# Will this change to a Trainium2 kernel pass its check?

The kernel runs 3 model parts in a row (llama1b, internvit, internlm) on the 8 cores of one Trainium2 chip. It is written with Tile and Bass and kept as a source tree under src/, which a build step joins into one file. The check builds it, runs it in the instruction-level simulator with the race detector on, and compares the outputs with a reference. The source before the change passes.

## The change

~~~diff
--- a/src/common/ping.py
+++ /dev/null
@@ -1,21 +0,0 @@
-from concourse.replica_groups import get_cc_xor_peer_info
-from src.common.lanes import Gate
-def ping(e, order):
-    e.ping_n = getattr(e, "ping_n", 0) + 1
-    e.pings = {r: Gate(e.tc, f"ping{e.ping_n}_{r}", []) for r in range(1, 8)}
-    if not hasattr(e, "ping_said"):
-        e.ping_said = Gate(e.tc, "pingsaid", [])
-    for r in e.pings:
-        e.pings[r].raise_by(1)
-    g = e.nc.gpsimd
-    for arm in g.switch_core_id(n=512):
-        rank = arm.logical % 8
-        to = get_cc_xor_peer_info(arm.logical, rank, node_id_4=arm.node_id_4)
-        if rank:
-            g.remote_sem_update(e.pings[rank].sem, e.ping_said.sem, pid=to.peer_pid, routing_id=to.peer_routing_id, dma_engine_mask=to.peer_dma_mask & -to.peer_dma_mask)
-            g.wait_ge(e.ping_said.sem, 1)
-    for arm in e.nc.sync.switch_core_id(n=512):
-        if arm.logical % 8 == 0:
-            for r in order:
-                e.nc.sync.wait_ge(e.pings[r].sem, e.pings[r].count)
-
--- a/src/common/stream.py
+++ b/src/common/stream.py
@@ -2,7 +2,7 @@
 class Stream:
     def __init__(self, e, tensors, now):
         self.e, self.tensors, self.gates = e, tensors, {}
-        self.queue, self.free, self.slot_of, self.mark, self.n = [], [(s, ()) for s in range(now)], {}, {}, 0
+        self.queue, self.free, self.slot_of, self.mark, self.n = [], [(s, (), e.sp) for s in range(now)], {}, {}, 0
         self.touched = set()
     def want(self, *loads):
         self.queue += loads
@@ -11,9 +11,9 @@
         e = self.e
         while self.queue and self.free:
             key, parts = self.queue.pop(0)
-            s, marks = self.free.pop(0)
+            s, marks, lane = self.free.pop(0)
             self.n += 1
-            e.sp.wait(*marks)
+            lane.wait(*marks)
             if self.n > SHARING or s not in self.gates:
                 self.gates[s] = e.gate(f"load{self.n:02d}", [self.tensors[s]])
             gate = self.gates[s]
@@ -21,18 +21,18 @@
             for i, (out, src) in enumerate(parts(self.tensors[s])):
                 if i and key == "w_q":
                     gate = e.gate(f"load{self.n:02d}b", [self.tensors[s]])
-                e.nc.sync.dma_start(out=out, in_=src, **how).then_inc(gate.sem, 16)
+                lane.eng.dma_start(out=out, in_=src, **how).then_inc(gate.sem, 16)
                 self.mark[key] = self.mark[key, i] = gate.raise_by(16)
             self.slot_of[key] = s
             self.touched.add(s)
     def tensor(self, key):
         self.touched.add(self.slot_of[key])
         return self.tensors[self.slot_of[key]]
-    def release(self, key, *marks):
-        self.free.append((self.slot_of[key], marks))
+    def release(self, key, *marks, lane=None):
+        self.free.append((self.slot_of[key], marks, lane or self.e.sp))
         self.feed()
     def join(self, slot, *marks):
-        self.free.append((slot, marks))
+        self.free.append((slot, marks, self.e.sp))
         self.feed()
 def view(slot, shape, at=0):
     n = 1
--- a/src/internlm/fold.py
+++ b/src/internlm/fold.py
@@ -18,6 +18,6 @@
         scaled = act.mark(nc.scalar.activation(out=w1[:, k, :], in_=w1[:, k, :], func=AF.Copy, scale=g[:, at : at + 1]))
         dve.wait(scaled)
         e.at["fold3", c, b] = dve.mark(nc.vector.scalar_tensor_tensor(out=w1[:, k, :], in0=w2[:, k, :], scalar=g[:, 8 + at : 9 + at], in1=w1[:, k, :], op0=OP.mult, op1=OP.add))
-def release(e, c, b, *marks):
-    e.stream.release(("w3", ("gate", "up")[c], 2 + b), e.at["fold3", c, b], *marks)
+def release(e, c, b, lane):
+    e.stream.release(("w3", ("gate", "up")[c], 2 + b), e.at["fold3", c, b], lane=lane)
 
--- a/src/orders.py
+++ b/src/orders.py
@@ -2,11 +2,11 @@
     F0 N0 w5 y0 w2 P0 f0 z0 F1 k0 R0 f1 Q1 h0 H0 F2 R1 f2 S0 h1 Q2 D0 H1 R2 M0 S1 D1 T0 t0 Q3 h2 H2 M1 V0 R3 S2 X0 h3 D2 T1 t1 Q4 M2
     V1 H3 R4 W0 X1 T2 t2 h4 W1 V2 S3 X2 H4 D3 W2 S4 D4 q5 M3 k5 R5 T3 t3 h5 A0 H5 M4 C0 V3 E0 T4 B0 t4 X3 S5 D5 V4 W3 M5 X4 T5 t5
     W4 V5 a0 X5 c0 W5 b0 d0 p0 G1"""
-HIDDEN = "g2 g3 u2 p2 u3 p3 A1 C1 E1 g4 B1 g5 u4 p4 u5 p5 g6 g7 u6 p6 u7 p7 I0 I1 I2 I3 I4 I5 I6 s0 s1 I7"
-HAND_OVER = "L1 s2 L2 s3 L3 s4 L4 s5 L5 a0 n0 R0 p0 r2 a1 n1 r3 r4 p1 b0"
-LAYER2 = "r5 Q0 R3 Q1"
+HIDDEN = "g2 g3 u2 p2 u3 p3 A1 C1 E1 g4 B1 g5 u4 p4 u5 p5 g6 g7 u6 p6 u7 p7 I0 I1 I2 I3 I4 I5 I6 I7"
+HAND_OVER = "L1 L2 L3 L4 L5 a0 n0 R0 p0 r2 a1 n1 r3 r4 p1 b0"
+LAYER2 = "r5 Q0 s0 s1 R3 s2 Q1"
 LAYER2B = """
     [ S0 D0 S1 v0 D1 c40 M0 c41 T0 S2 D2 M1 c42 T1 S3 D3 V0 M2 c43 T2 S4 D4 V1 X0 M3 c44 T3 V2 X1 W0 M4 V3 c45 T4 X2 W1 X3 c46 V4 W2
-    W3 X4 c47 W4 Y0 Y1 r8 e0 N0 r9 c52 c53 P0 s6 r12 s7 c54 c55 ] U0 G0 b1 U1 U2 U3 Z0 y0 G1 z0 Y2 b2"""
+    W3 X4 c47 W4 Y0 Y1 r8 e0 N0 r9 c52 c53 P0 s3 r12 s4 s5 c54 c55 ] U0 G0 b1 s6 s7 U1 U2 U3 Z0 y0 G1 z0 Y2 b2"""
 LAST = "G2 G3 G4 K0 K1 Z1 b3 K2 Z2 b4 K3 J0 J1 O0 b5 O1 b6"
 
--- a/src/steps.py
+++ b/src/steps.py
@@ -1,5 +1,4 @@
 from src.common import consts, rank0, vectors, warm
-from src.common.ping import ping
 from src.internlm import down as lm_down
 from src.internlm import fold as lm_fold
 from src.internlm import front as lm_front
@@ -36,8 +35,6 @@
     e.stream.want(*held[:n])
     del held[:n]
 def after_early(e, step, pid, held):
-    if step in ():
-        ping(e, {"R0": [1, 2, 3, 4, 5, 6, 7], "R5": [7, 6, 5, 4, 3, 2, 1], "B0": [4, 5, 6, 7, 1, 2, 3], "B1": [3, 2, 1, 7, 6, 5, 4]}[step])
     if step == "k0":
         consts.picker(e)
     elif step == "F2":
@@ -54,7 +51,7 @@
     elif step == "A0":
         more(e, held, 1, e.at["o2", "got"])
     elif step == "B0":
-        more(e, held, 1, e.at["h0", "got"])
+        more(e, held, 2, e.at["h0", "got"])
         middle.load(e, pid, 1)
     elif step == "B1":
         more(e, held, len(held), e.at["h1", "got"])
@@ -63,7 +60,7 @@
         e.pool.wait(e.stream.mark["w_up", 2])
         attention.send(e, 4)
         attention.send(e, 5)
-        more(e, held, 4, e.at["o5", "got"])
+        more(e, held, 3, e.at["o5", "got"])
         through = [lane.last() for lane in (e.pe, e.act, e.dve, e.pool)]
         e.stream.join(12, *through)
         e.stream.join(13, *through)
@@ -75,8 +72,6 @@
         iv_fold.load(e, 1, [e.at["fold", 0]])
     elif step == "I5":
         iv_fold.run(e, 1)
-    elif step == "s1":
-        lm_fold.release(e, 0, 0)
     elif step == "I7":
         e.at["hTB free"] = e.pe.last()
         e.nc.scalar.preload_act_table_set(LN_EXP)
@@ -91,12 +86,11 @@
     halves = {"R": f"r{2 * int(step[1:]) + 1}"}.get(step[0], step)
     if halves in SENDS:
         SENDS[halves](e)
-    if step in ("L2",):
-        ping(e, {"L2": [1, 2, 3, 4, 5, 6, 7], "L5": [7, 6, 5, 4, 3, 2, 1], "W4": [4, 5, 6, 7, 1, 2, 3], "P0": [3, 2, 1, 7, 6, 5, 4]}[step])
     if step in TABLES:
         e.nc.scalar.preload_act_table_set(TABLES[step])
-    if step == "s3":
-        lm_fold.release(e, 0, 1)
+    if step == "U3":
+        for b in range(2):
+            lm_fold.release(e, 0, b, lane=e.act)
     elif step == "N0":
         e.exchange.credit("part2 free", [e.arena.h3Tb[:]], [e.at[o, "sent"] for o in ("o20", "o21", "o22", "o23", "o24")])
     elif step == "L2":
~~~

## Review

The change removes ping, moves steps s0 to s7 in src/orders.py, and lets Stream loads run on another lane. What does the first part of src/steps.py do around the changed steps?

~~~text
$ cat -n src/steps.py | sed -n '1,80p'
1	from src.common import consts, rank0, vectors, warm
2	from src.common.ping import ping
3	from src.internlm import down as lm_down
4	from src.internlm import fold as lm_fold
5	from src.internlm import front as lm_front
6	from src.internlm import tail as lm_tail
7	from src.internlm import up as lm_up
8	from src.internvit import attention as iv_attention
9	from src.internvit import down as iv_down
10	from src.internvit import fold as iv_fold
11	from src.internvit import front as iv_front
12	from src.internvit import middle as iv_middle
13	from src.internvit import project as iv_project
14	from src.internvit import tail as iv_tail
15	from src.internvit import up as iv_up
16	from src.llama import attention, early, front, hidden, middle, rotary, tail
17	EARLY = {
18	    "N": early.norm, "P": early.spread, "F": front.columns, "f": front.factors, "Q": front.project, "q": front.queries, "y": front.queries_first, "z": front.queries_last, "k": front.keys_values, "R": rotary.products,
19	    "h": rotary.sums, "H": rotary.heads, "S": attention.scores, "D": attention.maxima, "J": attention.maxima_first, "K": attention.maxima_last,
20	    "M": attention.max_rows, "T": attention.weights, "t": attention.mask, "V": attention.values, "X": attention.columns, "W": attention.output,
21	    "A": middle.residual, "C": middle.factors, "E": middle.scale, "B": middle.spread, "G": lambda e, j: hidden.run(e, 0, j), "I": lambda e, j: hidden.run(e, 1, j),
22	    "g": lambda e, j: hidden.gate(e, 0, j), "u": lambda e, j: hidden.up(e, 0, j), "p": lambda e, j: hidden.multiply(e, 0, j), "w": warm.keep,
23	    "a": lambda e, j: hidden.part(e, 0, j, "gate", range(8)), "b": lambda e, j: hidden.part(e, 0, j, "gate", range(8, 16)),
24	    "c": lambda e, j: hidden.part(e, 0, j, "up", range(8)), "d": lambda e, j: hidden.part(e, 0, j, "up", range(8, 16)), "s": lm_fold.run,
25	}
26	LATE = {
27	    "L": tail.left, "a": tail.sum_left, "n": iv_front.norm, "p": iv_front.spread, "R": lambda e, i: (tail.right(e, 2 * i), tail.right(e, 2 * i + 1)), "r": tail.right, "c": tail.right_piece, "Y": tail.sum_right,
28	    "Q": iv_project.run, "v": iv_project.value_rows, "S": iv_attention.scores, "D": iv_attention.maxima, "M": iv_attention.max_rows,
29	    "T": iv_attention.weights, "V": iv_attention.values, "X": iv_attention.columns, "W": iv_attention.output,
30	    "e": iv_middle.early, "N": iv_middle.norm, "P": iv_middle.spread, "U": iv_up.run, "G": iv_down.run, "Z": iv_tail.run,
31	    "b": rank0.part, "w": warm.keep, "s": lm_fold.run, "y": lm_front.norm, "z": lm_front.spread, "K": lm_up.run, "J": lm_down.run, "O": lm_tail.run,
32	}
33	EXP, LN_EXP, GELU = "exp_and_others", "natural_log_exp_and_others", "gelu_apprx_tanh_and_others"
34	def more(e, held, n, *marks):
35	    e.sp.wait(*marks)
36	    e.stream.want(*held[:n])
37	    del held[:n]
38	def after_early(e, step, pid, held):
39	    if step in ():
40	        ping(e, {"R0": [1, 2, 3, 4, 5, 6, 7], "R5": [7, 6, 5, 4, 3, 2, 1], "B0": [4, 5, 6, 7, 1, 2, 3], "B1": [3, 2, 1, 7, 6, 5, 4]}[step])
41	    if step == "k0":
42	        consts.picker(e)
43	    elif step == "F2":
44	        rotary.load(e, 3, 6, e.nc.sync)
45	        vectors.load_biases(e)
46	        vectors.load_gains(e, [n for n in vectors.GAINS if n != "llama1b_g_a"], e.nc.sync)
47	        more(e, held, 1, e.at["hE", "got"])
48	        middle.load(e, pid, 0)
49	        more(e, held, 2)
50	    elif step == "Q2":
51	        consts.bias_rows(e)
52	    elif step == "W0":
53	        vectors.turn_biases(e)
54	    elif step == "A0":
55	        more(e, held, 1, e.at["o2", "got"])
56	    elif step == "B0":
57	        more(e, held, 1, e.at["h0", "got"])
58	        middle.load(e, pid, 1)
59	    elif step == "B1":
60	        more(e, held, len(held), e.at["h1", "got"])
61	    elif step == "W5":
62	        attention.send(e, 3)
63	        e.pool.wait(e.stream.mark["w_up", 2])
64	        attention.send(e, 4)
65	        attention.send(e, 5)
66	        more(e, held, 4, e.at["o5", "got"])
67	        through = [lane.last() for lane in (e.pe, e.act, e.dve, e.pool)]
68	        e.stream.join(12, *through)
69	        e.stream.join(13, *through)
70	    elif step == "I0":
71	        tail.clear(e)
72	        iv_fold.load(e, 0, [e.at["columns", 1]])
73	    elif step == "I3":
74	        iv_fold.run(e, 0)
75	        iv_fold.load(e, 1, [e.at["fold", 0]])
76	    elif step == "I5":
77	        iv_fold.run(e, 1)
78	    elif step == "s1":
79	        lm_fold.release(e, 0, 0)
80	    elif step == "I7":
~~~

The first part of src/steps.py is shown. What does the rest of the file do at s3 and the later steps?

~~~text
$ cat -n src/steps.py | sed -n '81,160p'
81	        e.at["hTB free"] = e.pe.last()
82	        e.nc.scalar.preload_act_table_set(LN_EXP)
83	SENDS = {
84	    "L2": lambda e: tail.send_left(e, 0), "L4": lambda e: tail.send_left(e, 1), "L5": lambda e: tail.send_left(e, 2),
85	    "b0": lambda e: tail.send_right(e, 0, 2), "r7": lambda e: tail.send_right(e, 2, 4), "r9": lambda e: tail.send_right(e, 4, 5),
86	    **{f"W{u}": lambda e, u=u: iv_attention.send(e, u, u + 1) for u in range(5)},
87	    "G0": lambda e: (iv_down.send(e, 0, 1), tail.send_right(e, 5, 7)), "G2": lambda e: iv_down.send(e, 1, 3), "G4": lambda e: iv_down.send(e, 3, 5),
88	}
89	TABLES = {"N0": GELU}
90	def after_late(e, step):
91	    halves = {"R": f"r{2 * int(step[1:]) + 1}"}.get(step[0], step)
92	    if halves in SENDS:
93	        SENDS[halves](e)
94	    if step in ("L2",):
95	        ping(e, {"L2": [1, 2, 3, 4, 5, 6, 7], "L5": [7, 6, 5, 4, 3, 2, 1], "W4": [4, 5, 6, 7, 1, 2, 3], "P0": [3, 2, 1, 7, 6, 5, 4]}[step])
96	    if step in TABLES:
97	        e.nc.scalar.preload_act_table_set(TABLES[step])
98	    if step == "s3":
99	        lm_fold.release(e, 0, 1)
100	    elif step == "N0":
101	        e.exchange.credit("part2 free", [e.arena.h3Tb[:]], [e.at[o, "sent"] for o in ("o20", "o21", "o22", "o23", "o24")])
102	    elif step == "L2":
103	        iv_front.ones(e)
104	        iv_fold.biases(e)
105	    elif step == "p1":
106	        for q in range(2):
107	            e.stream.release(("w_down", q), e.at["down"], e.at["h21", "got"])
108	    elif step == "Q1":
109	        e.stream.release("w2_qkv", e.at["qkv2", 1])
110	    elif step == "c55":
111	        e.exchange.credit("hid free", [t[:] for t in (e.arena.h4T, e.arena.recv4a, e.arena.recv4b, e.arena.y4)], [e.at["down"]])
112	    elif step == "b2":
113	        lm_down.residual(e)
114	def run_early(e, order, pid, held):
115	    for step in order.split():
116	        EARLY[step[0]](e, int(step[1]))
117	        after_early(e, step, pid, held)
118	def run_late(e, order):
119	    for step in order.split():
120	        if step in "[]":
121	            e.kept = e.banks.keep(1 if step == "[" else 0)
122	            continue
123	        LATE[step[0]](e, int(step[1:]))
124	        after_late(e, step)
~~~

src/steps.py showed run_early and run_late and the two old releases at s1 and s3; the diff shows the new ones at U3. What does the whole of src/internlm/fold.py read, write and wait on?

~~~text
$ cat -n src/internlm/fold.py | sed -n '1,40p'
1	from src.common import vectors
2	from src.common.names import AF, OP
3	from src.common.stream import view
4	def gains(e):
5	    if "g3" not in e.at:
6	        e.dve.wait(e.at["internlm_g_m"])
7	        e.at["g3"] = e.dve.mark(e.dve.copy(e.arena.small2[:, 40:56], vectors.gain(e, "internlm_g_m")))
8	    return e.arena.small2[:, 40:56]
9	def run(e, i):
10	    nc, act, dve, g = e.nc, e.act, e.dve, gains(e)
11	    c, b, h = i // 4, i // 2 % 2, i % 2
12	    key = lambda a: ("w3", ("gate", "up")[c], 2 * a + b)
13	    w1, w2 = (view(e.stream.tensor(key(a)), [4, 1024]) for a in range(2))
14	    act.wait(e.at["g3"], e.stream.mark[key(0)])
15	    dve.wait(e.stream.mark[key(1)])
16	    for k in (2 * h, 2 * h + 1):
17	        at = 4 * b + k
18	        scaled = act.mark(nc.scalar.activation(out=w1[:, k, :], in_=w1[:, k, :], func=AF.Copy, scale=g[:, at : at + 1]))
19	        dve.wait(scaled)
20	        e.at["fold3", c, b] = dve.mark(nc.vector.scalar_tensor_tensor(out=w1[:, k, :], in0=w2[:, k, :], scalar=g[:, 8 + at : 9 + at], in1=w1[:, k, :], op0=OP.mult, op1=OP.add))
21	def release(e, c, b, *marks):
22	    e.stream.release(("w3", ("gate", "up")[c], 2 + b), e.at["fold3", c, b], *marks)
~~~

src/steps.py showed calls of release and join, and the diff of src/common/stream.py shows that both call feed. What does src/common/stream.py do with each free slot, its gate and its waits, including lines outside the change?

~~~text
$ cat -n src/common/stream.py | sed -n '1,60p'
1	SHARING = 26
2	class Stream:
3	    def __init__(self, e, tensors, now):
4	        self.e, self.tensors, self.gates = e, tensors, {}
5	        self.queue, self.free, self.slot_of, self.mark, self.n = [], [(s, ()) for s in range(now)], {}, {}, 0
6	        self.touched = set()
7	    def want(self, *loads):
8	        self.queue += loads
9	        self.feed()
10	    def feed(self):
11	        e = self.e
12	        while self.queue and self.free:
13	            key, parts = self.queue.pop(0)
14	            s, marks = self.free.pop(0)
15	            self.n += 1
16	            e.sp.wait(*marks)
17	            if self.n > SHARING or s not in self.gates:
18	                self.gates[s] = e.gate(f"load{self.n:02d}", [self.tensors[s]])
19	            gate = self.gates[s]
20	            how = {} if key[0] == "x" or key in ("w_q", "w_kv", "w_o") else dict(max_dma_last_dim=2048)
21	            for i, (out, src) in enumerate(parts(self.tensors[s])):
22	                if i and key == "w_q":
23	                    gate = e.gate(f"load{self.n:02d}b", [self.tensors[s]])
24	                e.nc.sync.dma_start(out=out, in_=src, **how).then_inc(gate.sem, 16)
25	                self.mark[key] = self.mark[key, i] = gate.raise_by(16)
26	            self.slot_of[key] = s
27	            self.touched.add(s)
28	    def tensor(self, key):
29	        self.touched.add(self.slot_of[key])
30	        return self.tensors[self.slot_of[key]]
31	    def release(self, key, *marks):
32	        self.free.append((self.slot_of[key], marks))
33	        self.feed()
34	    def join(self, slot, *marks):
35	        self.free.append((slot, marks))
36	        self.feed()
37	def view(slot, shape, at=0):
38	    n = 1
39	    for s in shape:
40	        n *= s
41	    names = "abcd"[: len(shape)]
42	    return slot[:, at : at + n].rearrange(f"p ({' '.join(names)}) -> p {' '.join(names)}", **dict(zip(names, shape)))
43	def features(w, k):
44	    return w.rearrange("(p k) n -> p k n", k=k)
45	def blocks(w):
46	    return w.rearrange("(k p) n -> p k n", p=128)
~~~

src/steps.py showed release calls in three steps of run_late. Which lines of src/ use the stream, its release, join, want, mark, touched or tensor?

~~~text
$ grep -rnE 'stream|\bheld\b|Stream|\.touched' src
src/llama/tail.py:2:from src.common.stream import view
src/llama/tail.py:9:    w = view(e.stream.tensor(("w_down", q)), [8, 512])
src/llama/tail.py:10:    return [(e.arena.hid[:, j, 128 * t : 128 * t + 128], w[:, j, :], e.stream.mark["w_down", q]) for j in range(8)]
src/llama/front.py:2:from src.common.stream import view
src/llama/front.py:10:    x, ss = e.stream.tensor(("x", t))[:, 0:WIDTH], a.small[:, t : t + 1]
src/llama/front.py:11:    act.wait(e.stream.mark["x", t])
src/llama/front.py:17:        e.stream.release(("x", t), e.at["x turned", t], e.at["squared", t])
src/llama/front.py:20:    x, loaded = e.stream.tensor(("x", t))[:, 0:WIDTH], e.stream.mark["x", t]
src/llama/front.py:39:    pe, wq = e.pe, view(e.stream.tensor("w_q"), [16, 256])
src/llama/front.py:44:        pe.wait(ready, e.stream.mark["w_q", k // 8])
src/llama/front.py:52:    b, wkv = e.at["q", t], view(e.stream.tensor("w_kv"), [2, 16, 64])
src/llama/front.py:53:    pe.wait(e.stream.mark["w_kv"])
src/llama/front.py:58:        e.stream.release("w_q", e.at["qkv", t])
src/llama/front.py:59:        e.stream.release("w_kv", e.at["qkv", t])
src/llama/front.py:61:            e.stream.join(slot, e.at["qkv", t])
src/llama/early.py:29:    loaded = e.stream.mark["w_kv"]
src/llama/plan.py:1:from src.common.stream import blocks, features, view
src/llama/attention.py:2:from src.common.stream import view
src/llama/attention.py:26:    mix.output(e, C, t, view(e.stream.tensor("w_o"), [2, 2048]), part, [e.stream.mark["w_o"]], [e.at[f"o{t - 3}" if t > 2 else "hE", "sent"]])
src/llama/attention.py:28:        e.stream.release("w_o", e.at["1part", t, "pe"])
src/llama/middle.py:56:    loaded = [e.stream.mark["w_gate", 6]] if half else []
src/llama/hidden.py:1:from src.common.stream import view
src/llama/hidden.py:5:    w = view(e.stream.tensor(key), [16, 256])
src/llama/hidden.py:7:    e.pe.wait(e.stream.mark[key])
src/llama/hidden.py:12:        e.stream.release(key, e.at["hidden", c, n][1])
src/internvit/down.py:1:from src.common.stream import view
src/internvit/down.py:7:    w, part = view(e.stream.tensor("w2_down"), [4, 1024]), a.partM[:, SLOT[u], :]
src/internvit/project.py:2:from src.common.stream import view
src/internvit/project.py:8:    w, hT = view(e.stream.tensor("w2_qkv"), [8, 384]), e.arena.h2Tb if half else e.arena.h2Ta
src/internvit/project.py:14:    e.pe.wait(e.stream.mark["w2_qkv"])
src/internvit/plan.py:1:from src.common.stream import blocks, features, view
src/internvit/fold.py:1:from src.common.stream import view
src/internvit/fold.py:18:    dve.wait(*e.at["scale", i], e.stream.mark["w2_down"] if i else None)
src/internvit/fold.py:19:    w, row = view(e.stream.tensor("w2_down"), [4, 1024]) if i else a.wo2[:].unsqueeze(1), a.brow[32 * i : 32 * i + 1, :]
src/internvit/up.py:4:from src.common.stream import view
src/internvit/up.py:6:    return view(e.stream.tensor("w2_up"), [8, 512])
src/internvit/up.py:18:        e.pe.wait(e.at["h30", "got"], e.stream.mark["w2_up"])
src/schedule.py:12:    e.stream.want(loads[0])
src/schedule.py:22:    e.stream.want(*loads[1 : plan.FIRST])
src/schedule.py:31:            held = start(e)
(80 lines in all)
~~~

The stream grep showed src/llama/plan.py among the files that import from it. What does src/llama/plan.py give as load order and parts?

~~~text
$ cat -n src/llama/plan.py | sed -n '1,60p'
1	from src.common.stream import blocks, features, view
2	FIRST = 5
3	def loads(ins):
4	    w = lambda name: ins["llama1b_w_" + name]
5	    x = lambda t: (("x", t), lambda s: [(s[:, 0:2048], ins["llama1b_x"][128 * t : 128 * t + 128, :])])
6	    out = [
7	        x(0),
8	        ("w_q", lambda s: [(view(s, [16, 256])[:, 8 * i : 8 * i + 8], features(w("q")[:, :], 16)[:, 8 * i : 8 * i + 8]) for i in range(2)]),
9	        x(1),
10	        ("w_kv", lambda s: [(view(s, [16, 64], 1024 * i), features(w(c)[:, :], 16)) for i, c in enumerate("kv")]),
11	        x(2),
12	        ("w_o", lambda s: [(view(s, [2, 2048]), blocks(w("o")[:, :]))]),
13	    ]
14	    for c, j in (("gate", 0), ("gate", 2), ("up", 0), ("up", 2), ("gate", 4), ("up", 4), ("gate", 6), ("up", 6)):
15	        out.append((("w_" + c, j), lambda s, c=c, j=j: [(view(s, [16, 256]), features(w(c)[:, 128 * j : 128 * j + 256], 16))]))
16	    down = lambda s, q: [(view(s, [8, 512]), blocks(w("down")[:, 512 * q : 512 * q + 512]))]
17	    return out + [(("w_down", q), lambda s, q=q: down(s, q)) for q in range(4)]
~~~

The stream grep pointed to src/schedule.py lines 12 to 31. How does src/schedule.py run the orders?

~~~text
$ cat -n src/schedule.py | sed -n '1,70p'
1	from concourse import mybir
2	from src import orders, steps
3	from src.common import consts, rank0, vectors, warm
4	from src.common.env import Env
5	from src.common.names import BF
6	from src.common.sections import section
7	from src.internlm import plan as lm_plan
8	from src.internvit import plan as iv_plan
9	from src.llama import early, plan, rotary
10	def start(e):
11	    loads = [*plan.loads(e.ins), *iv_plan.loads(e.ins), *lm_plan.loads(e.ins)]
12	    e.stream.want(loads[0])
13	    vectors.load_gains(e, ["llama1b_g_a"], e.nc.scalar)
14	    rotary.load(e, 0, 3, e.nc.scalar)
15	    early.load(e)
16	    warm.start(e, 12)
17	    e.nc.scalar.preload_act_table_set(steps.EXP)
18	    consts.fill(e)
19	    e.exchange.hello()
20	    consts.fixed(e)
21	    e.sp.wait(e.at["queued"])
22	    e.stream.want(*loads[1 : plan.FIRST])
23	    return loads[plan.FIRST :]
24	def run(tc, ins, outs):
25	    e = Env(tc, ins, outs)
26	    nc = tc.nc
27	    e.y = rank0.buffers(nc, BF)
28	    queues = {mybir.EngineType.SP, mybir.EngineType.Activation}
29	    with tc.manual_schedule(engines=queues):
30	        with section(e, "main", [f"got_{part}" for part in rank0.NAMES]):
31	            held = start(e)
32	            pid = nc.sync.partition_id()
33	            steps.run_early(e, orders.ATTENTION1 + " " + orders.HIDDEN, pid, held)
34	            steps.run_late(e, " ".join((orders.HAND_OVER, orders.LAYER2, orders.LAYER2B, orders.LAST)))
35	            e.sp.wait(e.at["o24", "got"])
36	        for name, _, _ in rank0.PARTS:
37	            rank0.store(e, nc.sync, pid, name)
38	        for side in range(2):
39	            rank0.store_side(e, nc.sync, pid, side)
~~~

The stream grep was cut at 40 of 80 lines and stopped at src/schedule.py. Which lines of src/internlm use the stream, the fold or release?

~~~text
$ grep -rnE 'stream|fold|release|w3|view\(' src/internlm
src/internlm/down.py:2:from src.common.stream import view
src/internlm/down.py:12:        w, banks = view(e.stream.tensor(("w3", "down", q)), [8, 512]), [e.banks.next(e.pe) for _ in places]
src/internlm/down.py:13:        e.pe.wait(e.stream.mark["w3", "down", q])
src/internlm/plan.py:1:from src.common.stream import blocks, view
src/internlm/plan.py:8:            out.append((("w3", c, s), lambda t, src=src: [(view(t, [4, 1024]), src)]))
src/internlm/plan.py:9:    down = lambda t, q: [(view(t, [8, 512]), blocks(w("down")[:, 512 * q : 512 * q + 512]))]
src/internlm/plan.py:10:    return out + [(("w3", "down", q), lambda t, q=q: down(t, q)) for q in range(4)]
src/internlm/fold.py:3:from src.common.stream import view
src/internlm/fold.py:12:    key = lambda a: ("w3", ("gate", "up")[c], 2 * a + b)
src/internlm/fold.py:13:    w1, w2 = (view(e.stream.tensor(key(a)), [4, 1024]) for a in range(2))
src/internlm/fold.py:14:    act.wait(e.at["g3"], e.stream.mark[key(0)])
src/internlm/fold.py:15:    dve.wait(e.stream.mark[key(1)])
src/internlm/fold.py:20:        e.at["fold3", c, b] = dve.mark(nc.vector.scalar_tensor_tensor(out=w1[:, k, :], in0=w2[:, k, :], scalar=g[:, 8 + at : 9 + at], in1=w1[:, k, :], op0=OP.mult, op1=OP.add))
src/internlm/fold.py:21:def release(e, c, b, *marks):
src/internlm/fold.py:22:    e.stream.release(("w3", ("gate", "up")[c], 2 + b), e.at["fold3", c, b], *marks)
src/internlm/up.py:1:from src.common.stream import view
src/internlm/up.py:11:        pairs = [(view(e.stream.tensor(("w3", name, k // 4)), [4, 1024])[:, k % 4, at : at + 128], a.h4T[:, 0:N, 16 * k : 16 * k + 16], e.at["fold3", c, k // 4]) for k in range(8)]
src/internlm/up.py:15:        view3 = lambda x: x.rearrange("p (j n) -> p j n", j=4)
src/internlm/up.py:16:        e.at["hid3", half] = product(e, e.at["up3", 0], e.at["up3", 1], a.silu3[:, half], a.hid3T[:, 4 * half : 4 * half + 4, :], view3)
~~~

src/schedule.py showed iv_plan.loads in use, and the stream grep src/internvit/plan.py as its file. Which loads of the second layer, in which order, enter the queue?

~~~text
$ cat -n src/internvit/plan.py | sed -n '1,40p'
1	from src.common.stream import blocks, features, view
2	def loads(ins):
3	    w = lambda name: ins["internvit_w_" + name][:, :]
4	    qkv = lambda s: [(view(s, [8, 384])[:, :, 128 * i : 128 * i + 128], features(w(c), 8)) for i, c in enumerate("qkv")]
5	    return [
6	        ("w2_qkv", qkv),
7	        ("w2_up", lambda s: [(view(s, [8, 512]), features(w("up"), 8))]),
8	        ("w2_down", lambda s: [(view(s, [4, 1024]), blocks(w("down")))]),
9	    ]
~~~

The grep showed the w3 loads in src/internlm/plan.py at lines 8 to 10. In which order do the w3 keys enter the queue?

~~~text
$ cat -n src/internlm/plan.py | sed -n '1,12p'
1	from src.common.stream import blocks, view
2	def loads(ins):
3	    w = lambda c: ins["internlm_w_" + c]
4	    out = []
5	    for c in ("gate", "up"):
6	        for s in (0, 2, 1, 3):
7	            src = w(c)[1024 * (s // 2) : 1024 * (s // 2) + 1024, :].rearrange("(p b k) n -> p b k n", b=2, k=4)[:, s % 2]
8	            out.append((("w3", c, s), lambda t, src=src: [(view(t, [4, 1024]), src)]))
9	    down = lambda t, q: [(view(t, [8, 512]), blocks(w("down")[:, 512 * q : 512 * q + 512]))]
10	    return out + [(("w3", "down", q), lambda t, q=q: down(t, q)) for q in range(4)]
~~~

The hazards include the ordering lost with ping and the early load of w_gate 4. The stream grep showed the w_down reads at line 9 of src/llama/tail.py. Which right and left steps read w_down 0 and 1, and what does the down mark cover at p1?

~~~text
$ cat -n src/llama/tail.py | sed -n '1,80p'
1	from src.common import rows
2	from src.common.stream import view
3	from src.common.matmul import HALF, chain, share
4	from src.common.names import OP
5	PIECE_PLACE = (("partL", 0), ("partL", 1), ("partR", 0), ("partR", 1), ("partL", 2), ("partL", 0), ("partL", 1))
6	PIECE_SEND = ("r0", "r0", "r2", "r2", "r4", "r5", "r5")
7	LEFT_SENDS = ((0, 2), (2, 4), (4, 5))
8	def pairs_of(e, t, q):
9	    w = view(e.stream.tensor(("w_down", q)), [8, 512])
10	    return [(e.arena.hid[:, j, 128 * t : 128 * t + 128], w[:, j, :], e.stream.mark["w_down", q]) for j in range(8)]
11	def down(e, t, q, dst, free=()):
12	    e.pe.wait(e.at["product", 7 if t < 3 else 15])
13	    e.at["down"], done = share(e, pairs_of(e, t, q), dst, (e.act, e.dve)[q % 2], free, HALF)
14	    return done
15	def left(e, t):
16	    for q in range(2):
17	        e.at["left", t, q] = down(e, t, q, e.arena.partL[:, t - 1, 512 * q : 512 * q + 512])
18	def send_left(e, i):
19	    a, (lo, hi) = e.arena, LEFT_SENDS[i]
20	    e.exchange.send(f"l{i}", a.recvL[:, lo:hi, :], a.partL[:, lo:hi, :], [a.recvL, a.partL], [e.at["left", hi, q] for q in range(2)], **rows.BY_ROWS)
21	def clear(e):
22	    e.pool.wait(e.at["columns", 1])
23	    for lo in (32, 96):
24	        e.pool.settle()
25	        e.at["y0 clear"] = e.pool.mark(e.nc.gpsimd.memset(e.arena.y0[lo : lo + 32, 0:1024], 0.0))
26	    e.pool.settle()
27	def outputs(e, tiles, recv, half, side, ready):
28	    nc, a, dve, b = e.nc, e.arena, e.dve, e.banks.next(e.pe)
29	    row = lambda t: 16 * (t - 3 * half)
30	    (mark,) = rows.gather(e, (b, [(64 * c + row(t), rows.folded(recv(t))[:, :, c, :], ready(t)) for t in tiles for c in range(2)]))
31	    n, p = row(tiles[-1]) + 16, slice(512 * side, 512 * side + 512)
32	    out = rows.folded(a.y0[64 * half : 64 * half + n, 1024 * side : 1024 * side + 1024])
33	    pairs = lambda x: x.rearrange("r (p k) -> r p k", k=8)
34	    dve.wait(mark)
35	    for c in range(2):
36	        rw = slice(64 * c, 64 * c + n)
37	        b.free = dve.mark(nc.vector.tensor_tensor(out=out[:, :, c, :], in0=pairs(b.f[rw, :]), in1=pairs(rows.half_of(a.x1, half)[rw, p]), op=OP.add))
38	    return b.free
39	def sum_left(e, half):
40	    e.dve.wait(e.at["y0 clear"])
41	    e.at["y0", half] = outputs(e, ((1, 2), (3, 4, 5))[half], lambda t: e.arena.recvL[:, t - 1, :], half, 0, lambda t: e.at[f"l{(t - 1) // 2}", "got"])
42	def place(e, n):
43	    i, q = divmod(n, 2)
44	    name, slot = PIECE_PLACE[i]
45	    if i < 4:
46	        free = [e.at["l0", "sent"]] if i < 2 else [e.at["fold", 1]]
47	    else:
48	        free = [e.at["2values", 4]] if i == 4 else [e.at["r0", "sent"]]
49	    return max(i - 1, 0), 2 * min(i, 1) + q, getattr(e.arena, name)[:, slot, 512 * q : 512 * q + 512], free
50	def right(e, n):
51	    t, q, dst, free = place(e, n)
52	    e.at["right", n // 2, n % 2] = down(e, t, q, dst, free)
53	def right_piece(e, k):
54	    n, i = divmod(k, 4)
55	    t, q, dst, free = place(e, n)
56	    bank = e.kept[0] if i else e.banks.take(e.kept[0], e.pe)
57	    e.at["down"] = chain(e, bank.f, pairs_of(e, t, q)[2 * i : 2 * i + 2], start=i == 0, stop=i == 3)
58	    if i == 3:
59	        e.act.wait(e.at["down"], *free)
60	        bank.free = e.at["right", n // 2, n % 2] = e.act.mark(e.act.copy(dst, bank.f, HALF))
61	def send_right(e, lo, hi):
62	    a, (name, s) = e.arena, PIECE_PLACE[lo]
63	    part = getattr(a, name)
64	    after = [e.at["right", hi - 1, q] for q in range(2)] + [e.at["l1", "got"]]
65	    e.exchange.send(f"r{lo}", a.recvR[:, lo:hi, :], part[:, s : s + hi - lo, :], [a.recvR, part], after, **rows.BY_ROWS)
66	def sum_right(e, i):
67	    side = min(i, 1)
68	    e.dve.wait(*e.at["normed2", 0], *e.at["normed2", 1])
69	    e.at["y0 right", i] = outputs(e, ((0,), (0, 1, 2), (3, 4, 5))[i], lambda t: e.arena.recvR[:, t + side, :], i // 2, side, lambda t: e.at[PIECE_SEND[t + side], "got"])
~~~

src/llama/tail.py showed tile 0 of right reading w_down 0 and 1, at R0 before p1. w2_qkv is released at Q1. Does src/internvit/project.py finish every read of it before the mark qkv2, 1?

~~~text
$ cat -n src/internvit/project.py | sed -n '1,50p'
1	from src.common import vectors
2	from src.common.stream import view
3	from src.common.matmul import chain
4	from src.common.names import AF, OP
5	from src.common.turn import turn
6	from src.internvit.config import HALVES, TILES
7	def run(e, half):
8	    w, hT = view(e.stream.tensor("w2_qkv"), [8, 384]), e.arena.h2Tb if half else e.arena.h2Ta
9	    u0, u1 = HALVES[half]
10	    n, per = 128 * (u1 - u0), 16 * (u1 - u0)
11	    pairs = lambda i, ks: [(w[:, k, 128 * i : 128 * i + 128], hT[:, :, per * k : per * (k + 1)]) for k in ks]
12	    groups = [[2], [0], [1]] if half else [[0, 1], [2]]
13	    banks, ks = [e.banks.next(e.pe) for _ in groups], range(8)
14	    e.pe.wait(e.stream.mark["w2_qkv"])
15	    if half:
16	        e.pe.wait(e.at["h21a", "got"])
17	        for b, (i,) in zip(banks, groups):
18	            chain(e, b.f[:, 0:n], pairs(i, range(4)), stop=False)
19	        ks = range(4, 8)
20	    e.pe.wait(e.at[f"h2{half}", "got"])
21	    for b, parts in zip(banks, groups):
22	        for c, i in enumerate(parts):
23	            done = chain(e, b.f[:, c * n : (c + 1) * n], pairs(i, ks), start=not half)
24	        b.free = []
25	        for c, i in enumerate(parts):
26	            src = b.f[:, c * n : (c + 1) * n].rearrange("p (r u i) -> p r u i", r=8, i=16)
27	            b.free += evacuate(e, src, i, u0, u1 - u0, done)
28	    e.at["qkv2", half] = done
29	def evacuate(e, src, i, u0, n, done):
30	    nc, a = e.nc, e.arena
31	    bias = vectors.bias(e, "internvit_b_" + "qkv"[i])
32	    if i < 2:
33	        dst = a.k2T if i else a.q2T
34	        spans = [(e.act, slice(0, 64), dst[0:64, 0]), (e.dve, slice(64, 128), dst[0:64, 1])]
35	    else:
36	        spans = [(e.act, slice(0, 128), a.v2T[:])]
37	    marks = []
38	    for lane, rw, dst in spans:
39	        lane.wait(done, e.at["ones2"])
40	        o = dst[:, 128 * u0 : 128 * (u0 + n)].rearrange("p (u r i) -> p r u i", r=8, i=16)
41	        if lane is e.act:
42	            ins = nc.scalar.activation(out=o, in_=src[rw], func=AF.Identity, bias=bias[rw, :])
43	        else:
44	            ins = nc.vector.tensor_scalar(out=o, in0=src[rw], scalar1=bias[rw, :], scalar2=None, op0=OP.add)
45	        marks.append(lane.mark(ins))
46	    e.at["qkv2", i, u0] = marks
47	    return marks
48	def value_rows(e, _=0):
49	    a, b = e.arena, e.banks.next(e.pe)
50	    e.pe.wait(*e.at["qkv2", 2, 0], *e.at["qkv2", 2, 2])
~~~

src/internvit/project.py showed qkv2, 1 marking the last product on w2_qkv. No hazard opened by the lines read remains.

## Verdict

1. The change moves the fold steps, drops the ping, requests w_gate 4 at B0, and moves two releases to U3 on act.
2. Slots. w_gate 4 still takes the slot of x 0, whose release marks cover its act and pe readers (front.py 17). After the change w3 up 3 takes the slot of w_down 0, down 0 that of w_down 1, down 1 that of w2_qkv. p1 follows L1 to L5 and R0, which read w_down 0 and 1; qkv2, 1 marks the last w2_qkv product.
3. down 2 and 3 overwrite w3 gate 2 and 3. Only dve reads these in fold.py; s1 and s3 precede U3, and act waits for both fold3 marks. down.py waits for each load.
4. Loads after the 26th own their gates, so the Activation DMAs share no count.
5. Deadlock. s6 waits for up 3, loaded at p1 behind the down mark and h21, both earlier in program order. act at U3 waits for older dve work.
6. The ping held rank 0's sync queue and each peer's gpsimd briefly, and peers never waited for rank 0. The weightiest risk, the reassigned slots, is closed for w3 up 3 and down 0 to 3 by steps 2 and 3.

Forecast: passes.

## The check

~~~text
tile_stack_llama1b_internvit_internlm.py: 52 modules, 1624 lines
Relative error of output 0 in the simulator: 4.125e-03
Relative error of output 1 in the simulator: 5.474e-03
Relative error of output 2 in the simulator: 6.657e-03
1 passed
~~~

## What the pass rests on

The check passed with relative errors of 4.125e-03, 5.474e-03 and 6.657e-03. The wait chosen is the one in the release at p1, src/steps.py line 107 before the change. Does the kernel fail once those two marks are gone?

The release at p1 gives the slots of w_down 0 and 1 to w3 up 3 and w3 down 0. Its marks, down and h21 got, make the sync queue wait until the Tensor engine has finished L1 to L5 and R0. Without them the sync queue has waited last for the hidden products of I7, which precede those reads, so the new loads can overwrite w_down 0 and 1 while left and right still read them. The race detector should report a slot written by DMA against a read by the Tensor engine.

~~~diff
--- a/src/steps.py
+++ b/src/steps.py
@@ -98,7 +98,7 @@
         iv_fold.biases(e)
     elif step == "p1":
         for q in range(2):
-            e.stream.release(("w_down", q), e.at["down"], e.at["h21", "got"])
+            e.stream.release(("w_down", q))
     elif step == "Q1":
         e.stream.release("w2_qkv", e.at["qkv2", 1])
     elif step == "c55":
~~~

Data race: the build should succeed and the race detector should stop the run with a RaceCondition on the slot of w_down 0, likely slot3, between the w3 up 3 load on the sync queue and a matmul of a left step.

~~~text
tile_stack_llama1b_internvit_internlm.py: 52 modules, 1624 lines
E   concourse.bass_interp.WorkerRaceCondition: Worker process crashed during simulation: 1 (exit code 1), 2 (exit code 1), 3 (exit code 1), 4 (exit code 1), 5 (exit code 1), 6 (exit code 1), 7 (exit code 1), 8 (exit code 1)
E   Worker 1 raised bass_rust.RaceCondition: Single-core race (core 0)
E   WRITE(timed_kernel/slot3_97) without proper synchronization with prior op READ(timed_kernel/slot3_97) which is PE instruction #1147, but this WRITE is only synchronized with PE instructions through #1114. The current op is SDMA packets on HWDGE queue of SP (qSPDynamicHW) engines 0,1,2,3,4,5,6,7,8,9,10,11,12,13,14,15 (#65 on engine 0).
E   Prior Instruction I-3254 :  PE Matmult wait:S[dve]>=132 out=[dt.float32@banks_set+3072:[[4096, 128], [1, 512]]] in=[dt.bfloat16@timed_kernel/slot3_97_set:[[4096, 128], [1, 512]], dt.bfloat16@timed_kernel/hid_157_set+384:[[6144, 128], [1, 128]]] start_tensor_calc=True stop_tensor_calc=False tile_size=(128, 128) tile_position=(0, 0)  layer=timed_kernel
E   Current Instruction I-3474 :  SP DMACopy out=[dt.bfloat16@timed_kernel/slot3_97_set:[[4096, 128], [1024, 4], [1, 1024]]] in=[dt.bfloat16@internlm_w_up_set+1052672:[[8192, 128], [1024, 4], [1, 1024]]] queue=qSPDynamicHW mode=Copy oob_is_err=True cce_op=AluOpType.bypass single_packet=False ant_dge_precooked=True  update:S[load29]+=16 layer=timed_kernel
E   Prior READ AP: PhysicalAccessPattern(ap=[[4096, 128], [1, 512]], offset=0, dtype=dt.bfloat16, dynamic_ap_info=None, memref='timed_kernel/slot3_97', memsetref='timed_kernel/slot3_97_set', shape_register=None, bass_ap=None)
E   Current WRITE AP: PhysicalAccessPattern(ap=[[4096, 128], [1024, 4], [1, 1024]], offset=0, dtype=dt.bfloat16, dynamic_ap_info=None, memref='timed_kernel/slot3_97', memsetref='timed_kernel/slot3_97_set', shape_register=None, bass_ap=None)
E   Shadow view of prior READ:1212
E   Shadow view of current WRITE:1261
E   Prior Instruction Traceback:
E     File "test_sim_stack_llama1b_internvit_internlm.py", line 1161, in test_tile_stack_llama1b_internvit_internlm
E       _rtest()
E     File "test_sim_stack_llama1b_internvit_internlm.py", line 867, in test_tile_stack_llama1b_internvit_internlm
E       _ret = tile_stack_llama1b_internvit_internlm_kernel(tc, ins, outs)
E     File "src/main.py:6, in tile_stack_llama1b_internvit_internlm_kernel
E       schedule__run(tc, ins, outs)
E     File "src/schedule.py:34, in schedule__run
E       steps__run_late(e, " ".join((orders__HAND_OVER, orders__LAYER2, orders__LAYER2B, orders__LAST)))
E     File "src/steps.py:117, in steps__run_late
E       steps__LATE[step[0]](e, int(step[1:]))
E     File "src/llama/tail.py:17, in llama_tail__left
E       e.at["left", t, q] = llama_tail__down(e, t, q, e.arena.partL[:, t - 1, 512 * q : 512 * q + 512])
E     File "src/llama/tail.py:13, in llama_tail__down
E       e.at["down"], done = common_matmul__share(e, llama_tail__pairs_of(e, t, q), dst, (e.act, e.dve)[q % 2], free, common_matmul__HALF)
E     File "src/common/matmul.py:12, in common_matmul__share
E       done = common_matmul__chain(e, b.f[0:rows, 0 : dst.shape[1]], pairs)
E     File "src/common/matmul.py:7, in common_matmul__chain
E       ins = e.nc.tensor.matmul(out=out, lhsT=lhsT, rhs=rhs, start=start and i == 0, stop=stop and i == last)
E   Current Instruction Traceback:
E     File "test_sim_stack_llama1b_internvit_internlm.py", line 1161, in test_tile_stack_llama1b_internvit_internlm
E       _rtest()
E     File "test_sim_stack_llama1b_internvit_internlm.py", line 867, in test_tile_stack_llama1b_internvit_internlm
E       _ret = tile_stack_llama1b_internvit_internlm_kernel(tc, ins, outs)
E     File "src/main.py:6, in tile_stack_llama1b_internvit_internlm_kernel
E       schedule__run(tc, ins, outs)
E     File "src/schedule.py:34, in schedule__run
E       steps__run_late(e, " ".join((orders__HAND_OVER, orders__LAYER2, orders__LAYER2B, orders__LAST)))
E     File "src/steps.py:118, in steps__run_late
E       steps__after_late(e, step)
E     File "src/steps.py:101, in steps__after_late
...
E     File "src/common/stream.py:24, in feed
E       lane.eng.dma_start(out=out, in_=src, **how).then_inc(gate.sem, 16)
E   caused by RuntimeError: in instruction I-3474: OpDebugInfo(OpDebugInfoData { op_name: None, tensorizer_id: None, filename: Some("tile_stack_llama1b_internvit_internlm.py"), lineno: Some(242), bass_funcname: Some("common_stream__Stream.feed"), kernel_name: Some("test_tile_stack_llama1b_internvit_internlm:timed_kernel"), 
E   (The other workers' errors are in this exception's `raised`, and on stderr.)
1 failed
~~~

## Why

The changed kernel passes. At p1 the release of w_down 0 and 1 makes the sync queue wait for the marks down and h21 got before w3 up 3 is loaded into the slot of w_down 0. The try bears this out: with both marks removed, the race detector reported a RaceCondition on slot3, between that load on the SP queue (semaphore load29) and an earlier Tensor engine matmul of left in src/llama/tail.py that reads w_down. The runs do not isolate which of the two marks suffices, and no run removes the fold3 marks that act waits for at U3 or the marks that guard the early w_gate 4 load. In these runs, reusing the slots of w_down 0 and 1 held when the release carried down and h21 got, and failed when it carried neither.

Read before the verdict: src/steps.py:1-80, src/steps.py:81-160, src/internlm/fold.py:1-40, src/common/stream.py:1-60, src/llama/plan.py:1-60, src/schedule.py:1-70, src/internvit/plan.py:1-40, src/internlm/plan.py:1-12, src/llama/tail.py:1-80, src/internvit/project.py:1-50.
